# Will this change to a Trainium2 kernel pass its check?

The kernel runs 3 model parts in a row (wan, longf, mobilellm) on the 8 cores of one Trainium2 chip. It is written with Tile and Bass and kept as a source tree under src/, which a build step joins into one file. The check builds it, runs it in the instruction-level simulator with the race detector on, and compares the outputs with a reference. The source before the change passes.

## The change

~~~diff
--- a/src/wan/mod.py
+++ b/src/wan/mod.py
@@ -43,6 +43,8 @@
     nc, sb, vecs = kit.nc, kit.sb, kit.bank16(6)[:, 0:93]
     s.dve.after(s.pe, s.pe.did(nc.tensor.transpose(vecs, sb["vec_rows"][:, :], sb["ident"][0:93, 0:93])))
     s.dve.did(nc.vector.tensor_copy(sb["vecs"][:], vecs))
+    s.dve.after(s.dve)
+    s.dve.did(nc.vector.tensor_scalar(out=sb["vecs"][:, 12:24], in0=sb["vecs"][:, 12:24], scalar1=1.0, scalar2=None, op0=ALU.add))
     s.finish(s.dve, sb["vecs"], kit.ps[3])
     s.finish(s.pe, sb["vec_rows"], sb["ident"])
 def first(kit, s):
@@ -60,11 +62,10 @@
     return gather(kit, [rows(kit, "mod_a")], "R p f -> S (R p) f")
 def apply_first(kit, s, psum):
     nc, sb = kit.nc, kit.sb
-    add_up(kit, s, sb["mod_a_rows"][:, 0, :], psum)
-    s.dve.after(s.pe)
-    s.dve.did(nc.vector.tensor_tensor(out=sb["mod"][:, 0:24], in0=psum, in1=sb["vecs"][:, 0:24], op=ALU.add))
-    s.dve.after(s.dve)
-    return s.dve.did(nc.vector.tensor_scalar(out=sb["mod"][:, 12:24], in0=sb["mod"][:, 12:24], scalar1=1.0, scalar2=None, op0=ALU.add))
+    nc.tensor.matmul(psum, lhsT=sb["mod_a_rows"][:, 0, :], rhs=sb["halves"][:], start=True, stop=False)
+    s.act.after(s.pe, s.pe.did(nc.tensor.matmul(psum, lhsT=sb["ident_f"][:], rhs=sb["vecs"][:, 0:24], start=False, stop=True)))
+    s.finish(s.pe, sb["vecs"])
+    return s.act.did(nc.scalar.activation(sb["mod"][:, 0:24], psum, ACT.Copy))
 def second(kit, s, cols, half):
     partial(kit, s, ["w_mod_b0", "w_mod_b1", "w_mod_b2"], 1, range(12 * half, 12 * half + 12), cols, half == 1)
 def second_out(kit, s, cols, psum):
--- a/src/wan/norm.py
+++ b/src/wan/norm.py
@@ -14,92 +14,88 @@
         s.load("load_d", kit.sb[name], half(kit.sb[name], kit.ins[f"wan_{name}"], pid % 2, 0, 4), engine)
 def tile(kit, i):
     return kit.sb[f"x_half{i // 2}"][:, i % 2, :]
+class Measure:
+    def __init__(self, kit, s):
+        self.kit, self.s, self.roots = kit, s, {}
+        self.st = [kit.sb["ln_stat"][:, 21 * i:21 * i + 21] for i in range(C.TILES)]
+    def look(self, i):
+        for c in range(3):
+            stats(self.s, tile(self.kit, i), self.st[i], c, 3)
+        self.seen = moments(self.s, self.st[i], 3)
+        return self.seen
+    def root(self, i, seen):
+        self.s.act.after(self.s.dve, seen)
+        self.roots[i] = rsqrt(self.s, self.st[i][:, 20:21], self.st[i][:, 19:20], "eps6")
+    def divide(self, i):
+        self.s.dve.after(self.s.act, self.roots[i])
+        normalize(self.s, tile(self.kit, i), tile(self.kit, i), self.st[i][:, 18:19], self.st[i][:, 20:21])
+    def divide_by_act(self, i):
+        nc, (act, dve), mean, rstd = self.kit.nc, (self.s.act, self.s.dve), self.st[i][:, 18:19], self.st[i][:, 20:21]
+        dve.after(act, self.roots[i])
+        act.after(dve, dve.did(nc.vector.tensor_scalar(out=mean, in0=mean, scalar1=rstd, scalar2=-1.0, op0=ALU.mult, op1=ALU.mult)))
+        act.did(nc.scalar.activation(tile(self.kit, i), tile(self.kit, i), ACT.Identity, scale=rstd, bias=mean))
 def measure(kit):
     nc, sb = kit.nc, kit.sb
     with mod.spread_first(kit):
         with section(kit, "wan modulation a, norm") as s:
-            act, dve = s.act, s.dve
-            st = [sb["ln_stat"][:, 21 * i:21 * i + 21] for i in range(C.TILES)]
-            ends = {}
-            def look(i, other=None):
-                for c in range(3):
-                    stats(s, tile(kit, i), st[i], c, 3)
-                    if c == 0 and other is not None:
-                        mean, rstd = st[other][:, 18:19], st[other][:, 20:21]
-                        dve.after(act, ends[other])
-                        act.after(dve, dve.did(nc.vector.tensor_scalar(out=mean, in0=mean, scalar1=rstd, scalar2=-1.0, op0=ALU.mult, op1=ALU.mult)))
-                        act.did(nc.scalar.activation(tile(kit, other), tile(kit, other), ACT.Identity, scale=rstd, bias=mean))
-                moments(s, st[i], 3)
-                act.after(dve)
-                rsqrt(s, st[i][:, 20:21], st[i][:, 19:20], "eps6")
-                ends[i] = act.n
-            def divide(i):
-                dve.after(act, ends[i])
-                normalize(s, tile(kit, i), tile(kit, i), st[i][:, 18:19], st[i][:, 20:21])
+            x = Measure(kit, s)
             mod.condition(kit, s)
             nc.scalar.preload_act_table_set(EXP_SET)
             warm(kit, s, 2, 8)
-            look(0)
-            look(1, 0)
+            x.root(0, x.look(0))
+            seen = x.look(1)
+            x.divide_by_act(0)
+            x.root(1, seen)
             mod.vectors(kit, s)
             mod.first(kit, s)
-            s.sp.after(dve)
+            s.sp.after(s.dve)
             s.prefetch(2)
             load_rope(kit, s, nc.sync, kit.pid_sp)
             s.load("load_b", sb["mem"], [(sb["mem"][:], kit.ins["wan_mem"][:, :])])
             consts.load_pick(kit, s, nc.sync, kit.pid_sp)
-            look(2, 1)
-            s.finish(act, sb["x_half0"])
-            look(3)
-            divide(2)
-            divide(3)
-            s.finish(dve, sb["x_half1"])
-            s.finish(act, sb["ln_stat"], sb["eps6"])
+            x.divide_by_act(1)
+            s.finish(s.dve, sb["ln_stat"])
+            s.finish(s.act, sb["x_half0"], sb["ln_stat"], sb["eps6"])
             s.finish(s.pe, sb["heat"], kit.ps[1])
 class Turned:
     def __init__(self, kit, s):
-        self.kit, self.s, self.turned, self.emptied = kit, s, {}, {}
+        self.kit, self.s, self.turned, self.emptied, self.free = kit, s, {}, {}, {}
     def begin(self):
         kit, s = self.kit, self.s
-        warm(kit, s, 4, 14)
+        warm(kit, s, 4, 8)
         ready = mod.apply_first(kit, s, kit.bank(7)[:, 0:24])
-        s.act.after(s.dve, ready)
-        s.dve.after(s.dve, ready)
-        s.refill(s.dve, ready, "w_cq1")
+        self.free[7] = (s.act, ready)
+        s.refill(s.act, ready, "w_cq1")
+        return ready
+    def bank(self, b, k):
+        return 4 + k % 4 if b else k % 8
     def psum(self, b, k):
-        return self.kit.bank16(4 * b + k % 4)[:, 0:256]
+        return self.kit.bank16(self.bank(b, k))[:, 0:256]
     def turn(self, b, k):
         kit, pe = self.kit, self.s.pe
-        if k >= 4:
-            pe.after(*self.emptied[b, k - 4])
+        if self.bank(b, k) in self.free:
+            pe.after(*self.free[self.bank(b, k)])
         for a in range(2):
             last = kit.nc.tensor.transpose(self.psum(b, k)[:, a * 128:(a + 1) * 128], tile(kit, 2 * b + a)[:, k * 128:(k + 1) * 128], kit.sb["ident"][:])
         self.turned[b, k] = pe.did(last)
-    def modulate(self, b, k):
-        nc, sb, line, p = self.kit.nc, self.kit.sb, self.s.act if (k % 5 in (0, 2) if b else k < 8) else self.s.dve, self.psum(b, k)
+    def modulate(self, b, k, line):
+        nc, sb, p = self.kit.nc, self.kit.sb, self.psum(b, k)
         scale, shift, out = sb["mod"][:, 12 + k:13 + k], sb["mod"][:, k:k + 1], sb[f"h_t{b}"][:, k, :]
         line.after(self.s.pe, self.turned[b, k])
         if line is self.s.dve:
             n = line.did(nc.vector.tensor_scalar(out=out, in0=p, scalar1=scale, scalar2=shift, op0=ALU.mult, op1=ALU.add))
         else:
             n = line.did(nc.scalar.activation(out, p, ACT.Identity, scale=scale, bias=shift))
-        self.emptied[b, k] = (line, n)
-        self.s.touch(line, 4 * b + k % 4)
-    def run(self, b, ahead, step):
-        for k in range(C.KT + ahead):
-            if k < C.KT:
-                self.turn(b, k)
-                step()
-            if k >= ahead:
-                self.modulate(b, k - ahead)
+        self.emptied[b, k] = self.free[self.bank(b, k)] = (line, n)
+        self.s.touch(line, self.bank(b, k))
     def wait(self, b):
         for line in (self.s.act, self.s.dve):
             self.s.pe.after(line, max(n for (tiles, _), (by, n) in self.emptied.items() if tiles == b and by is line))
     def finish(self):
         s, sb = self.s, self.kit.sb
-        s.finish(s.pe, sb["x_half0"], sb["x_half1"], sb["ident"], sb["halves"], sb["mod_a_rows"], sb["heat"])
-        s.finish(s.dve, sb["mod"], sb["vecs"], sb["h_t0"], sb["h_t1"])
-        s.finish(s.act, sb["h_t0"], sb["h_t1"])
+        s.finish(s.pe, sb["x_half0"], sb["x_half1"], sb["ident"], sb["ident_f"], sb["halves"], sb["mod_a_rows"], sb["heat"])
+        s.finish(s.dve, sb["mod"], sb["h_t0"], sb["h_t1"], sb["x_half1"], sb["ln_stat"])
+        s.finish(s.act, sb["mod"], sb["h_t0"], sb["h_t1"], sb["ln_stat"], sb["eps6"])
 def rope_tables(kit, s):
     nc, sb = kit.nc, kit.sb
     for a in range(2):
--- a/src/wan/qkv.py
+++ b/src/wan/qkv.py
@@ -5,6 +5,7 @@
 from src.wan import config as C, memkv, mod, norm
 from src.wan.bias import bias_row
 QUERIES, KEYS = 0, 1
+BY_ACT = 7
 def project(kit, s, name, i, psum, step=lambda k: None):
     w = [s.weights(f"w_{name}{j}") for j in range(2)] if i == 0 else [kit.stream.get(f"w_{name}{j}") for j in range(2)]
     if name != "v":
@@ -53,13 +54,29 @@
     s.finish(s.dve, sb["raw"], sb["rope_a"], sb["rope_b"], sb["rot"], sb[gain], sb["cos2"], sb["sin2"])
 def queries(kit):
     with section(kit, "wan queries") as s:
-        tiles, at, left = norm.Turned(kit, s), [kit.bank(i)[:, 0:C.G] for i in range(C.TILES)], iter(range(C.KT))
+        tiles, x, at, left = norm.Turned(kit, s), norm.Measure(kit, s), [kit.bank(i)[:, 0:C.G] for i in range(C.TILES)], iter(range(C.KT))
+        act, dve = s.act, s.dve
         def turn(k):
             if k % 2 == 0 and (j := next(left, None)) is not None:
                 tiles.turn(1, j)
-                tiles.modulate(1, j)
-        tiles.begin()
-        tiles.run(0, 3, lambda: None)
+                tiles.modulate(1, j, act if j % 5 in (0, 2) else dve)
+        seen = [x.look(i) for i in (2, 3)]
+        ready = tiles.begin()
+        act.after(act, ready)
+        for k in range(8):
+            tiles.turn(0, k)
+        for k in range(BY_ACT):
+            tiles.modulate(0, k, act)
+            if k in (2, 4):
+                x.root(1 + k // 2, seen[k // 2 - 1])
+        for k in range(8, C.KT):
+            tiles.turn(0, k)
+        dve.after(act, ready)
+        for k in range(BY_ACT, C.KT):
+            tiles.modulate(0, k, dve)
+        for i in (2, 3):
+            x.divide(i)
+        s.pe.after(dve)
         for _ in range(2):
             turn(0)
         tiles.wait(0)
~~~

## Review

The change moves layer-norm work of tiles 2 and 3 into the queries section and replaces an addition on the vector engine by a matmul. Open hazards: banks reused by Turned, statistics of tiles 2 and 3. What does norm.py hold around the changed code?

~~~text
$ cat -n src/wan/norm.py | sed -n '1,62p'
1	from src.common import consts
2	from src.common.base import ACT, ALU, EXP_SET
3	from src.common.lines import section
4	from src.common.norms import moments, normalize, rsqrt, stats
5	from src.common.warm import warm
6	from src.wan import config as C, mod
7	from src.wan.tokens import half
8	def load(kit, s, piece, *queues):
9	    x = kit.sb[f"x_half{piece}"]
10	    for i, (engine, pid) in enumerate(queues):
11	        s.load(f"load_x{piece}", x, half(x, kit.ins["wan_x"], pid % 2, 2 * piece, 2)[i::len(queues)], engine)
12	def load_rope(kit, s, engine, pid):
13	    for name in ("cos", "sin"):
14	        s.load("load_d", kit.sb[name], half(kit.sb[name], kit.ins[f"wan_{name}"], pid % 2, 0, 4), engine)
15	def tile(kit, i):
16	    return kit.sb[f"x_half{i // 2}"][:, i % 2, :]
17	def measure(kit):
18	    nc, sb = kit.nc, kit.sb
19	    with mod.spread_first(kit):
20	        with section(kit, "wan modulation a, norm") as s:
21	            act, dve = s.act, s.dve
22	            st = [sb["ln_stat"][:, 21 * i:21 * i + 21] for i in range(C.TILES)]
23	            ends = {}
24	            def look(i, other=None):
25	                for c in range(3):
26	                    stats(s, tile(kit, i), st[i], c, 3)
27	                    if c == 0 and other is not None:
28	                        mean, rstd = st[other][:, 18:19], st[other][:, 20:21]
29	                        dve.after(act, ends[other])
30	                        act.after(dve, dve.did(nc.vector.tensor_scalar(out=mean, in0=mean, scalar1=rstd, scalar2=-1.0, op0=ALU.mult, op1=ALU.mult)))
31	                        act.did(nc.scalar.activation(tile(kit, other), tile(kit, other), ACT.Identity, scale=rstd, bias=mean))
32	                moments(s, st[i], 3)
33	                act.after(dve)
34	                rsqrt(s, st[i][:, 20:21], st[i][:, 19:20], "eps6")
35	                ends[i] = act.n
36	            def divide(i):
37	                dve.after(act, ends[i])
38	                normalize(s, tile(kit, i), tile(kit, i), st[i][:, 18:19], st[i][:, 20:21])
39	            mod.condition(kit, s)
40	            nc.scalar.preload_act_table_set(EXP_SET)
41	            warm(kit, s, 2, 8)
42	            look(0)
43	            look(1, 0)
44	            mod.vectors(kit, s)
45	            mod.first(kit, s)
46	            s.sp.after(dve)
47	            s.prefetch(2)
48	            load_rope(kit, s, nc.sync, kit.pid_sp)
49	            s.load("load_b", sb["mem"], [(sb["mem"][:], kit.ins["wan_mem"][:, :])])
50	            consts.load_pick(kit, s, nc.sync, kit.pid_sp)
51	            look(2, 1)
52	            s.finish(act, sb["x_half0"])
53	            look(3)
54	            divide(2)
55	            divide(3)
56	            s.finish(dve, sb["x_half1"])
57	            s.finish(act, sb["ln_stat"], sb["eps6"])
58	            s.finish(s.pe, sb["heat"], kit.ps[1])
59	class Turned:
60	    def __init__(self, kit, s):
61	        self.kit, self.s, self.turned, self.emptied = kit, s, {}, {}
62	    def begin(self):
~~~

norm.py and the change show that banks 4*b + k%4 become bank 4+k%4 for b=1 and k%8 for b=0, and that x_half1 loses its reader in measure. Where does the source name the section helper, its line class and its finish, touch, refill and after methods?

~~~text
$ grep -rnE 'def (section|finish|touch|refill|after|did|load|drop|hold|prefetch|weights|bank|bank16|gather)\b|^class ' src
src/wan/down.py:33:class Own:
src/wan/down.py:55:    def drop(self, first=0, end=5):
src/wan/down.py:58:    def finish(self):
src/wan/norm.py:8:def load(kit, s, piece, *queues):
src/wan/norm.py:59:class Turned:
src/wan/norm.py:98:    def finish(self):
src/wan/bias.py:3:def load(kit, s):
src/wan/cross.py:6:class Cross:
src/wan/wide.py:3:class Wide:
src/wan/wide.py:27:    def drop(self, hold=False, first=0):
src/wan/up.py:14:        def weights(m):
src/wan/attention.py:23:class Gates:
src/mobilellm/project.py:4:class Tiles:
src/mobilellm/project.py:87:    def finish(self):
src/mobilellm/enter.py:6:def load(kit, s, engine):
src/mobilellm/hidden.py:6:class Hidden:
src/common/base.py:17:class Kit:
src/common/base.py:21:    def bank(self, b):
src/common/base.py:25:    def bank16(self, b):
src/common/arena.py:38:class Arena:
src/common/lines.py:2:class Line:
src/common/lines.py:5:    def did(self, inst, by=1):
src/common/lines.py:9:    def after(self, line, n=None):
src/common/lines.py:11:class Section:
src/common/lines.py:17:    def finish(self, line, *tensors, n=None):
src/common/lines.py:21:    def touch(self, line, *banks):
src/common/lines.py:24:    def load(self, group, tensor, parts, engine=None, reads=()):
src/common/lines.py:32:    def weights(self, name, line=None):
src/common/lines.py:38:    def drop(self, name, line=None, n=None, hold=False):
src/common/lines.py:46:    def refill(self, line=None, n=None, upto=None, pace=None):
src/common/lines.py:57:    def prefetch(self, count, engine=None):
src/common/lines.py:81:def section(kit, name):
src/common/stream.py:4:class Load:
src/common/stream.py:21:class Stream:
src/common/exchange.py:23:def gather(kit, pairs, pattern, wholes=(), sends=None, ahead=False):
src/common/attend.py:3:class Part:
src/common/attend.py:7:class Unit:
src/common/attend.py:16:class Attend:
src/common/attend.py:158:    def finish(self, *read):
src/longf/down.py:7:class Down:
(45 lines in all)
~~~

The grep pointed to src/common/lines.py for the sync machinery. How do did, after, finish, touch and refill set waits and records there?

~~~text
$ cat -n src/common/lines.py | sed -n '1,80p'
1	from contextlib import contextmanager
2	class Line:
3	    def __init__(self, engine, sem):
4	        self.engine, self.sem, self.n = engine, sem, 0
5	    def did(self, inst, by=1):
6	        inst.then_inc(self.sem, by)
7	        self.n += by
8	        return self.n
9	    def after(self, line, n=None):
10	        self.engine.wait_ge(line.sem, line.n if n is None else n)
11	class Section:
12	    def __init__(self, kit):
13	        nc, sem = kit.nc, kit.sems
14	        self.kit, self.done, self.loaded, self.read, self.groups, self.touched, self.recent = kit, {}, {}, {}, {}, {}, []
15	        self.pe, self.dve, self.act = Line(nc.tensor, sem["pe"]), Line(nc.vector, sem["dve"]), Line(nc.scalar, sem["act"])
16	        self.pool, self.sp = Line(nc.gpsimd, sem["pool"]), Line(nc.sync, sem["sp"])
17	    def finish(self, line, *tensors, n=None):
18	        self.done.setdefault((line.sem, line.n if n is None else n), []).extend(t[:] for t in tensors)
19	    def claim(self, line, *tensors):
20	        line.engine.clobber_nop([line.engine.lower_ap(t[:]) for t in tensors])
21	    def touch(self, line, *banks):
22	        for bank in banks:
23	            self.touched[line.sem, bank // 2] = line.n
24	    def load(self, group, tensor, parts, engine=None, reads=()):
25	        engine = engine or self.kit.nc.sync
26	        sem = self.kit.sems[group]
27	        entry = self.groups.setdefault(group, [sem, 0, []])
28	        for dst, src in parts:
29	            engine.dma_start(out=dst, in_=src).then_inc(sem, 16)
30	            entry[1] += 16
31	        entry[2] += [tensor, *reads]
32	    def weights(self, name, line=None):
33	        stream = self.kit.stream
34	        slot = stream.slot(name)
35	        if slot in self.loaded:
36	            (line or self.pe).engine.wait_ge(stream.sems[slot], self.loaded[slot])
37	        return stream.get(name)
38	    def drop(self, name, line=None, n=None, hold=False):
39	        stream, line = self.kit.stream, line or self.pe
40	        self.read[stream.slot(name)] = (line, line.n if n is None else n)
41	        stream.release(name)
42	        if not hold:
43	            self.refill()
44	    def release(self, name):
45	        self.kit.stream.release(name)
46	    def refill(self, line=None, n=None, upto=None, pace=None):
47	        stream = self.kit.stream
48	        if line:
49	            self.sp.after(line, n)
50	        while (slot := stream.free(upto)) is not None:
51	            if slot in self.read:
52	                self.sp.after(*self.read[slot])
53	            if pace and len(self.recent) >= pace:
54	                self.sp.engine.wait_ge(*self.recent[-pace])
55	            self.loaded[slot] = stream.issue(self.loaded.get(slot, 0))
56	            self.recent.append((stream.sems[slot], self.loaded[slot]))
57	    def prefetch(self, count, engine=None):
58	        stream = self.kit.stream
59	        for _ in range(count):
60	            slot = stream.free(None)
61	            self.loaded[slot] = stream.issue(engine=engine)
62	    def keep(self, *names, line=None):
63	        stream, line = self.kit.stream, line or self.pe
64	        for name in names:
65	            self.read[stream.slot(name)] = (line, line.n)
66	    def close(self):
67	        stream = self.kit.stream
68	        for slot, (line, n) in self.read.items():
69	            if slot not in self.loaded:
70	                self.finish(line, stream.slots[slot], n=n)
71	        for (sem, pair), n in self.touched.items():
72	            self.done.setdefault((sem, n), []).append(self.kit.ps[pair][:])
73	        for line in (self.pe, self.dve, self.act, self.pool, self.sp):
74	            if line.n:
75	                self.done.setdefault((line.sem, line.n), [])
76	        for sem, n, tensors in self.groups.values():
77	            self.done.setdefault((sem, n), []).extend(t[:] for t in tensors)
78	        for slot, n in self.loaded.items():
79	            self.done.setdefault((stream.sems[slot], n), []).append(stream.slots[slot][:])
80	@contextmanager
~~~

The lines showed finish tying tensors to a section's semaphore counts. Which lines of the source name the statistics tensor, vecs, eps6, x_half tiles, identity tiles and mod, so that writers and lifetimes can be listed?

~~~text
$ grep -rnE 'ln_stat|"vecs"|eps6|x_half|ident_f|"ident"|\["mod"\]|"mod"|mod_a_rows|"halves"' src
src/landing.py:5:    ("mod_a_rows",), ("sum_rows",), ("mod_b_rows", "m_r_all"),
src/wan/down.py:44:        self.added[c] = self.s.pe.did(self.kit.nc.tensor.matmul(self.banks[c], lhsT=self.kit.sb["ident"][:], rhs=other, start=False, stop=True))
src/wan/down.py:61:        self.s.finish(self.s.pe, sb["hid"], sb["ident"], sb[f"part{self.half}_oth"])
src/wan/norm.py:9:    x = kit.sb[f"x_half{piece}"]
src/wan/norm.py:16:    return kit.sb[f"x_half{i // 2}"][:, i % 2, :]
src/wan/norm.py:22:            st = [sb["ln_stat"][:, 21 * i:21 * i + 21] for i in range(C.TILES)]
src/wan/norm.py:34:                rsqrt(s, st[i][:, 20:21], st[i][:, 19:20], "eps6")
src/wan/norm.py:52:            s.finish(act, sb["x_half0"])
src/wan/norm.py:56:            s.finish(dve, sb["x_half1"])
src/wan/norm.py:57:            s.finish(act, sb["ln_stat"], sb["eps6"])
src/wan/norm.py:76:            last = kit.nc.tensor.transpose(self.psum(b, k)[:, a * 128:(a + 1) * 128], tile(kit, 2 * b + a)[:, k * 128:(k + 1) * 128], kit.sb["ident"][:])
src/wan/norm.py:80:        scale, shift, out = sb["mod"][:, 12 + k:13 + k], sb["mod"][:, k:k + 1], sb[f"h_t{b}"][:, k, :]
src/wan/norm.py:100:        s.finish(s.pe, sb["x_half0"], sb["x_half1"], sb["ident"], sb["halves"], sb["mod_a_rows"], sb["heat"])
src/wan/norm.py:101:        s.finish(s.dve, sb["mod"], sb["vecs"], sb["h_t0"], sb["h_t1"])
src/wan/query.py:41:    scaled = rsqrt(s, total, total, "eps6", 1.0 / C.D)
src/wan/query.py:53:    s.finish(act, sb["square"], sb["eps6"])
src/wan/cross.py:46:            n = dve.did(dve.engine.tensor_scalar(out=sb["diag4"][:, j, :], in0=sb["ident"][:], scalar1=inverse[:, j:j + 1], scalar2=None, op0=ALU.mult))
src/wan/cross.py:116:        s.finish(s.dve, sb["p2_t"], sb["ident"], *(sb[f"q2_t{c}"] for c in range(3)))
src/wan/cross_output.py:37:            rsqrt(s, st[:, 20:21], st[:, 19:20], "eps6")
src/wan/cross_output.py:49:                line.after(pe, pe.did(nc.tensor.transpose(p, sb["x2_h"][:, k * 128:(k + 1) * 128], sb["ident"][:])))
src/wan/cross_output.py:50:                scale, shift, out = sb["mod"][:, 48 + k:49 + k], sb["mod"][:, 36 + k:37 + k], sb[f"h2{k // 4}"][:, k % 4, :]
src/wan/cross_output.py:58:            s.finish(dve, sb["x2"], sb["x1"], sb["x2_h"], sb["stat"], sb["mod"])
src/wan/cross_output.py:59:            s.finish(act, sb["eps6"])
src/wan/cross_output.py:60:            s.finish(pe, *(sb[f"cmix{c}"] for c in range(3)), sb["x2_h"], sb["ident"], sb["heat"], *kit.ps)
src/wan/plan.py:6:    ("vec_rows", [93, 128], BF, "w_mod", "w_ln"), ("vecs", [128, 93], F32, "w_mod", "w_up"),
src/wan/plan.py:7:    ("mod_a", [128, 12], F32, "w_mod", "w_ln"), ("mod_a_row", [12, 1, 128], F32, "w_mod", "w_q"), ("mod_a_rows", [96, 1, 128], F32, "w_mod", "w_q"),
src/wan/plan.py:10:    ("mod", [128, 72], F32, "w_mod", "w_co"),
src/wan/plan.py:17:    *((f"x_half{j}", [128, 2, D], BF, "w_mod", "w_q") for j in range(2)), ("ln_stat", [128, 84], F32, "w_mod", "w_ln"), *((f"h_t{b}", [128, KT, 256], BF, "w_q", "w_qkv") for b in range(2)),
src/wan/mod.py:29:        last = nc.tensor.transpose(psum_out[:, 128 * i:128 * i + 128], cols[:, 12 * i:12 * i + 12], kit.sb["ident_f"][:])
src/wan/mod.py:33:    return s.pe.did(kit.nc.tensor.matmul(psum, lhsT=rows, rhs=kit.sb["halves"][:], start=True, stop=True))
src/wan/mod.py:44:    s.dve.after(s.pe, s.pe.did(nc.tensor.transpose(vecs, sb["vec_rows"][:, :], sb["ident"][0:93, 0:93])))
src/wan/mod.py:45:    s.dve.did(nc.vector.tensor_copy(sb["vecs"][:], vecs))
src/wan/mod.py:46:    s.finish(s.dve, sb["vecs"], kit.ps[3])
src/wan/mod.py:47:    s.finish(s.pe, sb["vec_rows"], sb["ident"])
src/wan/mod.py:55:    s.finish(s.pe, sb["cond"], sb["ident_f"])
src/wan/mod.py:63:    add_up(kit, s, sb["mod_a_rows"][:, 0, :], psum)
src/wan/mod.py:65:    s.dve.did(nc.vector.tensor_tensor(out=sb["mod"][:, 0:24], in0=psum, in1=sb["vecs"][:, 0:24], op=ALU.add))
src/wan/mod.py:67:    return s.dve.did(nc.vector.tensor_scalar(out=sb["mod"][:, 12:24], in0=sb["mod"][:, 12:24], scalar1=1.0, scalar2=None, op0=ALU.add))
src/wan/mod.py:74:    s.finish(s.pe, sb["cond"], sb["ident_f"])
src/wan/mod.py:82:        out=order(sb["mod"][:, 24:72], "t i"), in0=order(psum, "i t"), in1=order(sb["vecs"][:, 24:72], "t i"), op=ALU.add))
(84 lines in all)
~~~

plan.py line 17 gives ln_stat the span w_mod to w_ln while the change leaves plan.py alone. In which order do the stages stand, and which tensors of plan.py begin after w_ln?

~~~text
$ cat -n src/wan/plan.py | sed -n '1,75p'
1	from src.common.base import BF, F32
2	from src.wan.config import D, G, H, HALF, HEADS, HT, KT, TILES
3	STAGES = ["w_mod", "w_ln", "w_q", "w_qkv", "w_attn", "w_mix", "w_o", "w_cq", "w_cross", "w_co", "w_up", "w_down", "w_out"]
4	BUFFERS = [
5	    ("cond_row", [1, 384], BF, "w_mod", "w_ln"), ("cond", [128, 3], BF, "w_mod", "w_attn"),
6	    ("vec_rows", [93, 128], BF, "w_mod", "w_ln"), ("vecs", [128, 93], F32, "w_mod", "w_up"),
7	    ("mod_a", [128, 12], F32, "w_mod", "w_ln"), ("mod_a_row", [12, 1, 128], F32, "w_mod", "w_q"), ("mod_a_rows", [96, 1, 128], F32, "w_mod", "w_q"),
8	    ("mod_b", [128, 24], F32, "w_qkv", "w_qkv"), ("mod_b_row", [12, 2, 128], F32, "w_qkv", "w_attn"), ("mod_b_rows", [96, 2, 128], F32, "w_qkv", "w_attn"),
9	    ("gate_rows", [12, 2, 128], BF, "w_qkv", "w_attn"),
10	    ("mod", [128, 72], F32, "w_mod", "w_co"),
11	    ("mem", [128, D], BF, "w_mod", "w_qkv"), ("mem_t", [128, KT, 128], BF, "w_qkv", "w_qkv"),
12	    ("mk", [128, G], BF, "w_qkv", "w_qkv"), ("memkv", [128, 6, 128], BF, "w_qkv", "w_o"),
13	    ("memkv_all", [128, 8, 6, 128], BF, "w_qkv", "w_cross"),
14	    ("brow", [128, D], BF, "w_attn", "w_cq"), ("brow_g", [128, 768], BF, "w_mod", "w_qkv"),
15	    ("g_q", [128, G], BF, "w_mod", "w_qkv"), ("g_k", [128, G], BF, "w_mod", "w_qkv"), ("g_ck", [128, G], BF, "w_mod", "w_qkv"),
16	    ("g_cq", [128, D], BF, "w_attn", "w_cq"),
17	    *((f"x_half{j}", [128, 2, D], BF, "w_mod", "w_q") for j in range(2)), ("ln_stat", [128, 84], F32, "w_mod", "w_ln"), *((f"h_t{b}", [128, KT, 256], BF, "w_q", "w_qkv") for b in range(2)),
18	    ("cos", [128, TILES, 64], BF, "w_mod", "w_q"), ("sin", [128, TILES, 64], BF, "w_mod", "w_q"),
19	    ("cos2", [128, TILES, 64, 2], BF, "w_q", "w_qkv"), ("sin2", [128, TILES, 64, 2], BF, "w_q", "w_qkv"),
20	    ("raw", [128, 2, G], BF, "w_q", "w_qkv"), ("rope_a", [128, 2, G], BF, "w_q", "w_qkv"), ("rope_b", [128, 2, G], BF, "w_q", "w_qkv"),
21	    ("rot", [128, 2, TILES, G], BF, "w_q", "w_qkv"), ("square", [128, 512], BF, "w_q", "w_cq"),
22	    ("ssq", [128, 9], F32, "w_q", "w_qkv"), ("sum_row", [9, 128], F32, "w_qkv", "w_qkv"), ("sum_rows", [72, 128], F32, "w_qkv", "w_qkv"),
23	    ("rstd", [128, 9], F32, "w_qkv", "w_qkv"), ("stat", [128, 64], F32, "w_o", "w_co"),
24	    ("diag8", [128, 8, 128], BF, "w_qkv", "w_qkv"), ("diag4", [128, 4, 128], BF, "w_o", "w_cross"), ("diag_m", [128, 128], BF, "w_qkv", "w_qkv"),
25	    *((f"k_{o}{h}", [128, 512], BF, "w_qkv", "w_attn") for h in range(HEADS) for o in ("own", "oth")),
26	    ("v_own", [128, TILES, G], BF, "w_qkv", "w_attn"), ("v_oth", [128, TILES, G], BF, "w_qkv", "w_attn"),
27	    *((f"q_t{h}", [128, 512], BF, "w_qkv", "w_attn") for h in range(HEADS)),
28	    ("prob_wide", [128, 3, 1024], BF, "w_attn", "w_attn"), ("prob_t_wide", [128, 3, 1024], BF, "w_attn", "w_attn"),
29	    ("diag", [128, 3, 2, 128], BF, "w_attn", "m_attn"), ("att_stat", [128, 24], F32, "w_attn", "m_attn"),
30	    *((f"mix{h}", [128, 8, 64], BF, "w_attn", "w_mix") for h in range(3)), *((f"mix_all{h}", [128, 8, 64], BF, "w_attn", "w_o") for h in range(3)),
31	    ("x_own", [128, D], BF, "w_attn", "w_o"), ("gate2", [128, D], BF, "w_attn", "w_o"), ("gate5", [128, D], BF, "w_attn", "l_o"),
32	    ("x1", [128, D], F32, "w_o", "w_up"), ("b_co", [128, D], BF, "w_attn", "w_o"), ("b_down", [128, D], BF, "w_up", "w_up"), ("x1_b", [128, D], BF, "w_o", "w_o"), *((f"x1_t{c}", [128, 4, 128], BF, "w_o", "w_cq") for c in range(3)),
33	    ("q2", [128, D], BF, "w_o", "w_cq"), *((f"q2_t{c}", [128, 4, 128], BF, "w_o", "w_cross") for c in range(3)), ("cq", [128, 4], F32, "w_o", "w_cross"),
34	    ("p2", [128, H, 256], BF, "w_o", "w_cross"), ("p2_t", [128, 2 * H, 128], BF, "w_o", "w_cross"),
35	    *((f"cmix{c}", [128, 4, 128], BF, "w_o", "w_co") for c in range(3)), ("x2", [128, D], F32, "w_co", "l_o"),
36	    ("x2_h", [128, D], BF, "w_co", "w_co"), *((f"h2{o}{c}", [128, 4, 128], BF, "w_co", "w_up") for c in range(3) for o in ("", "_oth")),
37	    ("hid", [128, HT, 256], BF, "w_up", "l_o"), ("x2g", [128, 384], F32, "w_down", "l_o"),
38	    *((f"part{i}{o}", [128, HALF], BF, "w_down", "l_o") for i in range(2) for o in ("", "_oth")),
39	    *((f"y0_{h}", [128, HALF], BF, "w_down", "l_down") for h in ("lo", "hi")),
40	]
~~~

The span of ln_stat in plan.py is the hazard to decide. How does src/common/arena.py place tensors by span?

~~~text
$ cat -n src/common/arena.py | sed -n '1,80p'
1	from src.common.base import BF, F32, U8, nbytes
2	ARENA_BYTES = 206 * 1024
3	RING_SLOTS, SLOT_BYTES = 20, 6144
4	PAD = 64
5	FAR = 5
6	def round_up(n):
7	    return (n + PAD - 1) // PAD * PAD
8	def plan(rows, stages, base):
9	    for far in range(FAR, 0, -1):
10	        out = place(rows, stages, base, far)
11	        if not isinstance(out, str):
12	            return out
13	    raise AssertionError(out)
14	def place(rows, stages, base, far):
15	    at = {s: i for i, s in enumerate(stages)}
16	    size_of = lambda r: round_up(nbytes(r[1], r[2]))
17	    life = lambda r: at[r[4]] - at[r[3]] + 1
18	    todo = sorted(rows, key=lambda r: (life(r) < len(stages), -life(r) * size_of(r), r[0]))
19	    placed, out = [], {}
20	    for name, shape, dtype, first, last in todo:
21	        lo, hi, size = at[first], at[last], round_up(nbytes(shape, dtype))
22	        assert lo <= hi and name not in out, name
23	        best = None
24	        for offset in sorted({0, *(o + s for o, s, _, _ in placed), *(o - size for o, _, _, _ in placed)}):
25	            if offset < 0 or offset + size > base:
26	                continue
27	            gap = far
28	            for o, s, a, b in placed:
29	                if o < offset + size and offset < o + s:
30	                    gap = min(gap, a - hi if a > hi else lo - b)
31	            if gap > 0 and (best is None or gap > best[0]):
32	                best = (gap, offset)
33	        if not best:
34	            return f"{name}: no {size} bytes at {first}..{last}"
35	        placed.append((best[1], size, lo, hi))
36	        out[name] = (best[1], shape, dtype)
37	    return out
38	class Arena:
39	    def __init__(self, ctx, nc, rows, groups, stages):
40	        region = ctx.enter_context(nc.sbuf_tensor("arena", [128, ARENA_BYTES], U8))
41	        base = nc.lookup_mloc(region).addr
42	        self.ring = [
43	            nc.alloc_sbuf_tensor_at(f"ring{i}", [128, SLOT_BYTES // 2], BF, offset=base + i * SLOT_BYTES)
44	            for i in range(RING_SLOTS)
45	        ]
46	        at, self.of, named = RING_SLOTS * SLOT_BYTES, {}, {r[0]: r for r in rows}
47	        for group in groups:
48	            size = 0
49	            for name in group:
50	                _, shape, dtype, _, _ = named.pop(name)
51	                self.of[name] = nc.alloc_sbuf_tensor_at(name, list(shape), dtype, offset=base + at)
52	                size = max(size, round_up(nbytes(shape, dtype)))
53	            at += size
54	        for name, (offset, shape, dtype) in plan(list(named.values()), stages, ARENA_BYTES - at).items():
55	            self.of[name] = nc.alloc_sbuf_tensor_at(name, list(shape), dtype, offset=base + at + offset)
56	        self.ps = [ctx.enter_context(nc.psum_tensor(f"ps{i}", [128, 1024], F32)) for i in range(4)]
57	    def __getitem__(self, name):
58	        return self.of[name]
~~~

arena.py places the tensors outside its groups greedily, those alive in all stages first and the rest by life times size, and lets them share bytes when their stages do not overlap, so ln_stat may lie under a tensor of w_q such as h_t0. How does a section open and close in the rest of src/common/lines.py?

~~~text
$ cat -n src/common/lines.py | sed -n '80,130p'
80	@contextmanager
81	def section(kit, name):
82	    s = Section(kit)
83	    with kit.tc.tile_critical(name=name, done=s.done):
84	        yield s
85	        s.close()
~~~

The section hands its done table to tile_critical when it opens, and s.close() completes the table at the end. The placement of ln_stat against the tensors of w_q is still undecided and needs sizes: which values of D, KT, G, TILES and the other constants does src/wan/config.py give?

~~~text
$ cat -n src/wan/config.py | sed -n '1,30p'
1	T, D, H, MEM = 1024, 1536, 12, 256
2	KT, HEADS, G, TILES = 12, 3, 384, 4
3	SCALE = 0.088388348
4	HID = 2240
5	HT = 18
6	UP_BLOCKS = [(c, min(512, HID - c)) for c in range(0, HID, 512)]
7	HALF = D // 2
8	GROUPED = ("core_a", "core_b")
9	SPEC = {
10	    "wan_w_mod": (GROUPED, None), "wan_cond": (None, GROUPED), "wan_mem": ("hbm", None), "wan_w_up": (None, "hbm"), "wan_b_up": ("hbm",), "wan_w_down": ("hbm", None),
11	    **{f"wan_w_{n}": (None, GROUPED) for n in ("q", "k", "v", "ck", "cv")},
12	    **{f"wan_{n}": (GROUPED,) for n in ("b_q", "b_k", "b_v", "b_ck", "b_cv", "g_qn", "g_kn", "g_ckn")},
13	}
~~~

The constants of the wan stage are one part of the sizes. Which rows, and of what type, does src/common/consts.py list?

~~~text
$ cat -n src/common/consts.py | sed -n '1,60p'
1	import numpy as np
2	from src.common.base import ALU, BF, F32, ds
3	from src.common.lines import section
4	ROWS = [
5	    ("ident", [128, 128], BF), ("ident_f", [128, 128], F32), ("ones_sq", [128, 128], BF),
6	    ("eps6", [128, 1], F32), ("eps5", [128, 1], F32), ("pick", [72, 9], F32), ("halves", [96, 24], F32), ("heat", [128, 512], BF), ("lower", [128, 128], BF), ("upper", [128, 128], BF),
7	]
8	NEG = -(2.0 ** 100)
9	def pick_table():
10	    out = np.zeros((2, 8, 9, 9), np.float32)
11	    for t in range(2):
12	        out[t, t::2] = np.eye(9)
13	    return out.reshape(2, 72, 9)
14	def halves_table():
15	    out = np.zeros((8, 12, 2, 12), np.float32)
16	    for r in range(8):
17	        out[r, :, r % 2, :] = np.eye(12)
18	    return out.reshape(96, 24)
19	def load_halves(kit, s, engine):
20	    halves = kit.nc.inline_tensor(halves_table())
21	    s.load("load_c0", kit.sb["halves"], [(kit.sb["halves"][:], halves[:, :])], engine)
22	def load_pick(kit, s, engine, pid):
23	    table = kit.nc.inline_tensor(pick_table())
24	    s.load("load_c", kit.sb["pick"], [(kit.sb["pick"][:], table[ds(pid % 2, 1), :, :].rearrange("a r c -> (a r) c"))], engine)
25	def build(kit):
26	    nc, sb = kit.nc, kit.sb
27	    with section(kit, "constants") as s:
28	        fills = (("heat", 0.5), ("ident", 1.0), ("ident_f", 1.0), ("lower", 0.0), ("upper", 0.0), ("ones_sq", 1.0), ("eps6", 1e-6), ("eps5", 1e-5))
29	        filled = {name: s.dve.did(nc.vector.memset(sb[name][:], value)) for name, value in fills}
30	        for name, op, sign, fill in (
31	            ("ident", ALU.is_equal, 1, 0.0), ("ident_f", ALU.is_equal, 1, 0.0), ("lower", ALU.is_ge, 1, NEG), ("upper", ALU.is_ge, -1, NEG),
32	        ):
33	            s.pool.after(s.dve, filled[name])
34	            done = s.pool.did(nc.gpsimd.affine_select(
35	                out=sb[name][:], in_=sb[name][:], pattern=[[-sign, 128]], compare_op=op, fill=fill, base=0, channel_multiplier=sign))
36	            s.finish(s.pool, sb[name], n=done)
37	        for name in ("ones_sq", "heat", "eps6", "eps5"):
38	            s.finish(s.dve, sb[name], n=filled[name])
~~~

The landing groups and the length of the arena left after them decide the available bytes. Which groups does src/landing.py take out of the plan?

~~~text
$ cat -n src/landing.py | sed -n '1,40p'
1	GROUPS = (
2	    ("memkv_all", "l_x", "m_yt", "y2_all"),
3	    ("k_oth0", "l_mix_all"), ("k_oth1",), ("k_oth2",),
4	    ("v_oth", "m_mix_a_all"),
5	    ("mod_a_rows",), ("sum_rows",), ("mod_b_rows", "m_r_all"),
6	    ("mix_all0", "h2_oth0", "part0_oth", "m_mix_b_all"), ("mix_all1", "h2_oth1", "part1_oth", "m_xr"), ("mix_all2", "h2_oth2", "m_part_oth"),
7	)
~~~

The two helpers on the statistics decide what look now does in the queries section. What do stats, moments, rsqrt and normalize in src/common/norms.py issue, count and return?

~~~text
$ cat -n src/common/norms.py | sed -n '1,50p'
1	from src.common.base import ACT, ALU
2	def rsqrt(s, out, x, eps, scale=1.0):
3	    act = s.act
4	    act.did(act.engine.activation(out, x, ACT.Ln, bias=s.kit.sb[eps][0:x.shape[0], :], scale=scale))
5	    act.after(act)
6	    return act.did(act.engine.activation(out, out, ACT.Exp, scale=-0.5))
7	def rsqrt_once(s, out, x, eps, scale=1.0):
8	    return s.act.did(s.act.engine.activation(out, x, ACT.Abs_reciprocal_sqrt, bias=s.kit.sb[eps][0:x.shape[0], :], scale=scale))
9	def stats(s, x, st, c, chunks):
10	    n = x.shape[1] // chunks
11	    return s.dve.did(s.dve.engine.bn_stats(out=st[:, 6 * c:6 * c + 6], in_=x[:, c * n:(c + 1) * n]))
12	def moments(s, st, chunks):
13	    s.dve.after(s.dve)
14	    end = 6 * chunks
15	    return s.dve.did(s.dve.engine.bn_aggr(out=st[:, end:end + 2], in_=st[:, 0:end].rearrange("p (c s) -> p c s", s=6)))
16	def normalize(s, out, x, mean, rstd):
17	    return s.dve.did(s.dve.engine.tensor_scalar(out=out, in0=x, scalar1=mean, scalar2=rstd, op0=ALU.subtract, op1=ALU.mult))
~~~

Placed by hand, the greedy plan likely puts ln_stat inside h_t0, which the change makes live together. One size rule is unread: does nbytes in src/common/base.py count bytes per partition, without the first dimension?

~~~text
$ cat -n src/common/base.py | sed -n '1,40p'
1	from concourse import bass, mybir
2	BF, F32, U8 = mybir.dt.bfloat16, mybir.dt.float32, mybir.dt.uint8
3	ALU, ACT, AX = mybir.AluOpType, mybir.ActivationFunctionType, mybir.AxisListType
4	PE, DVE, SCALAR, POOL, SP = (
5	    mybir.EngineType.PE, mybir.EngineType.DVE, mybir.EngineType.Activation, mybir.EngineType.Pool, mybir.EngineType.SP,
6	)
7	CORES = 8
8	GROUPS = [list(range(CORES))]
9	EXP_SET, RSQRT_SET = "natural_log_exp_and_others", "abs_reciprocal_sqrt_and_small"
10	HEADS_FROM = 2
11	SIZE = {BF: 2, F32: 4, U8: 1}
12	def nbytes(shape, dtype):
13	    n = SIZE[dtype]
14	    for d in shape[1:]:
15	        n *= d
16	    return n
17	class Kit:
18	    def __init__(self, tc, ins, outs):
19	        self.tc, self.nc, self.ins, self.outs = tc, tc.nc, ins, outs
20	        self.sb, self.stream, self.turn, self.collected = None, None, 0, 0
21	    def bank(self, b):
22	        return self.ps[b // 2][:, (b % 2) * 512:(b % 2) * 512 + 512]
23	    def pair(self, p):
24	        return self.ps[p][:, :]
25	    def bank16(self, b):
26	        return self.bank(b).bitcast(BF)
27	def head_group(pid):
28	    return (pid + 6 - HEADS_FROM) % 6
29	def ds(start, size):
30	    return bass.ds(start, size)
~~~

base.py line 14 answers the question: nbytes multiplies shape[1:], so sizes are per partition. With these sizes the greedy placement, worked by hand with far 1, puts ln_stat inside h_t0.

## Verdict

1. The change moves look, root and divide for tiles 2 and 3 from measure into queries, but plan.py line 17 still ends ln_stat at w_ln, while h_t0 begins at w_q.
2. arena.py lines 30 to 32 let such tensors share bytes. Worked by hand, with far 1 the lowest fit is x_half1 ending at 15168, h_t0 at 15168 to 21312, cond_row at 15168 to 15936, ln_stat at 15936 to 16320: h_t0 bytes 768 to 1152.
3. Statistics of tile 2 take ln_stat bytes 168 to 252 and of tile 3 bytes 252 to 336, so h_t0 bytes 936 to 1104. Slices k=1 (512 to 1024) and k=2 (1024 to 1536) cover them.
4. Before, ln_stat was finished in measure, one section earlier. Now modulate(0, 1) and modulate(0, 2) on act wait for pe and ready; root(2) waits for seen only after k=2. Nothing in queries orders these writes with the bn_stats and bn_aggr writes on dve: data race, and the values are also overwritten.
5. Closed: banks, by free (bank 7 waits for ready); x_half1, by s.pe.after(dve); divide, by dve.after(act, roots); mod, by the waits on ready; no wait cycle found.
6. Open: Tile's boundary treatment of shared bytes, and the hand placement, which no output has printed.

Forecast: data race.

## The check

~~~text
tile_stack_wan_longf_mobilellm.py: 49 modules, 2657 lines
E   concourse.bass_interp.WorkerRaceCondition: Worker process crashed during simulation: 1 (exit code 1), 3 (exit code 1), 4 (exit code 1), 5 (exit code 1), 6 (exit code 1), 7 (exit code 1)
E   Worker 1 raised bass_rust.RaceCondition: Single-core race (core 0)
E   WRITE(timed_kernel/h_t0_166) without proper synchronization with prior op READ(timed_kernel/ln_stat_280) which is DVE instruction #26, but this WRITE is only synchronized with DVE instructions through #22.
E   Prior Instruction I-506 : DVE BNStatsAggregate wait:S[dve]>=25 out=[dt.float32@timed_kernel/ln_stat_280_set+60:[[84, 128], [1, 2]]] in=[dt.float32@timed_kernel/ln_stat_280_set+42:[[84, 128], [1, 18]]]  update:S[dve]++1 layer=timed_kernel
E   Current Instruction I-576 : ACT Activation wait:S[pe]>=7 out=[dt.bfloat16@timed_kernel/h_t0_166_set+256:[[3072, 128], [1, 256]]] in=[dt.bfloat16@ps0_set+1024:[[2048, 128], [1, 256]], dt.float32@timed_kernel/mod_214_set+1:[[72, 128], [1, 1]], dt.float32@timed_kernel/mod_214_set+13:[[72, 128], [1, 1]], 0] func=ActivationFunctionType.Identity  update:S[act]++1 layer=timed_kernel
E   Prior READ AP: PhysicalAccessPattern(ap=[[84, 128], [1, 18]], offset=42, dtype=dt.float32, dynamic_ap_info=None, memref='timed_kernel/ln_stat_280', memsetref='timed_kernel/ln_stat_280_set', shape_register=None, bass_ap=None)
E   Current WRITE AP: PhysicalAccessPattern(ap=[[3072, 128], [1, 256]], offset=256, dtype=dt.bfloat16, dynamic_ap_info=None, memref='timed_kernel/h_t0_166', memsetref='timed_kernel/h_t0_166_set', shape_register=None, bass_ap=None)
E   Shadow view of prior READ:148
E   Shadow view of current WRITE:209
E   Prior Instruction Traceback:
E     File "test_sim_stack_wan_longf_mobilellm.py", line 1161, in test_tile_stack_wan_longf_mobilellm
E       _rtest()
E     File "test_sim_stack_wan_longf_mobilellm.py", line 867, in test_tile_stack_wan_longf_mobilellm
E       _ret = tile_stack_wan_longf_mobilellm_kernel(tc, ins, outs)
E     File "src/main.py:7, in tile_stack_wan_longf_mobilellm_kernel
E       schedule__run(tc, ins, outs)
E     File "src/schedule.py:99, in schedule__run
E       schedule__wan_layer(kit, y0)
E     File "src/schedule.py:38, in schedule__wan_layer
E       wan_qkv__queries(kit)
E     File "src/wan/qkv.py:63, in wan_qkv__queries
E       seen = [x.look(i) for i in (2, 3)]
E     File "src/wan/norm.py:24, in look
E       self.seen = common_norms__moments(self.s, self.st[i], 3)
E     File "src/common/norms.py:15, in common_norms__moments
E       return s.dve.did(s.dve.engine.bn_aggr(out=st[:, end:end + 2], in_=st[:, 0:end].rearrange("p (c s) -> p c s", s=6)))
E   Current Instruction Traceback:
E     File "test_sim_stack_wan_longf_mobilellm.py", line 1161, in test_tile_stack_wan_longf_mobilellm
E       _rtest()
E     File "test_sim_stack_wan_longf_mobilellm.py", line 867, in test_tile_stack_wan_longf_mobilellm
E       _ret = tile_stack_wan_longf_mobilellm_kernel(tc, ins, outs)
E     File "src/main.py:7, in tile_stack_wan_longf_mobilellm_kernel
E       schedule__run(tc, ins, outs)
E     File "src/schedule.py:99, in schedule__run
E       schedule__wan_layer(kit, y0)
E     File "src/schedule.py:38, in schedule__wan_layer
E       wan_qkv__queries(kit)
E     File "src/wan/qkv.py:69, in wan_qkv__queries
E       tiles.modulate(0, k, act)
E     File "src/wan/norm.py:88, in modulate
E       n = line.did(nc.scalar.activation(out, p, common_base__ACT.Identity, scale=scale, bias=shift))
E   caused by RuntimeError: in instruction I-576: OpDebugInfo(OpDebugInfoData { op_name: None, tensorizer_id: None, filename: Some("tile_stack_wan_longf_mobilellm.py"), lineno: Some(2298), bass_funcname: Some("wan_norm__Turned.modulate"), kernel_name: Some("test_tile_stack_wan_longf_mobilellm:timed_kernel"), 
E   (The other workers' errors are in this exception's `raised`, and on stderr.)
1 failed
~~~

## Finding the cause

The run answered the question: a RaceCondition between the bn_aggr read of ln_stat and the act write of h_t0 at element 256, slice k=1, as the placement by hand had it. The patch extends ln_stat to w_q. Does the kernel pass once the two tensors no longer share bytes?

The message names the write of h_t0 by act (I-576, elements 256 to 511, bytes 512 to 1023, modulate(0, 1)) against the read of ln_stat by bn_aggr on dve (I-506, elements 42 to 59, bytes 168 to 239, look(2)). Both tensors lie on the same bytes because plan.py line 17 ends ln_stat at w_ln and starts h_t0 at w_q, and arena.py lines 30 to 32 let such lives share bytes. The change's line seen = [x.look(i) for i in (2, 3)] in queries carries ln_stat into w_q. There act waits for S[pe]>=7 and knows dve instructions through #22, while bn_aggr is #26. A wait alone would not do, since root and divide read the statistics after h_t0 slices 1 and 2 are written.

~~~diff
--- a/src/wan/plan.py
+++ b/src/wan/plan.py
@@ -14,7 +14,7 @@
     ("brow", [128, D], BF, "w_attn", "w_cq"), ("brow_g", [128, 768], BF, "w_mod", "w_qkv"),
     ("g_q", [128, G], BF, "w_mod", "w_qkv"), ("g_k", [128, G], BF, "w_mod", "w_qkv"), ("g_ck", [128, G], BF, "w_mod", "w_qkv"),
     ("g_cq", [128, D], BF, "w_attn", "w_cq"),
-    *((f"x_half{j}", [128, 2, D], BF, "w_mod", "w_q") for j in range(2)), ("ln_stat", [128, 84], F32, "w_mod", "w_ln"), *((f"h_t{b}", [128, KT, 256], BF, "w_q", "w_qkv") for b in range(2)),
+    *((f"x_half{j}", [128, 2, D], BF, "w_mod", "w_q") for j in range(2)), ("ln_stat", [128, 84], F32, "w_mod", "w_q"), *((f"h_t{b}", [128, KT, 256], BF, "w_q", "w_qkv") for b in range(2)),
     ("cos", [128, TILES, 64], BF, "w_mod", "w_q"), ("sin", [128, TILES, 64], BF, "w_mod", "w_q"),
     ("cos2", [128, TILES, 64, 2], BF, "w_q", "w_qkv"), ("sin2", [128, TILES, 64, 2], BF, "w_q", "w_qkv"),
     ("raw", [128, 2, G], BF, "w_q", "w_qkv"), ("rope_a", [128, 2, G], BF, "w_q", "w_qkv"), ("rope_b", [128, 2, G], BF, "w_q", "w_qkv"),
~~~

The check likely passes. With ln_stat alive through w_q, the placement may not put it on h_t0 or on any other tensor of w_q, and 384 bytes likely still find room, so the order of dve, act and pe in queries stays as the change wrote it and the outputs likely match the reference.

~~~text
tile_stack_wan_longf_mobilellm.py: 49 modules, 2657 lines
Relative error of output 0 in the simulator: 2.553e-03
Relative error of output 1 in the simulator: 5.174e-03
Relative error of output 2 in the simulator: 6.191e-03
1 passed
~~~

## Why

The change moves the statistics, rsqrt and division of tiles 2 and 3 from measure into queries, but src/wan/plan.py still ends ln_stat at w_ln while h_t0 begins at w_q. src/common/arena.py lets planned tensors whose stages do not overlap share bytes. The run raised RaceCondition: act's write of h_t0 in modulate(0, 1) conflicted with the bn_aggr read of ln_stat in look(2), DVE instruction #26, while the write was synchronized with DVE through #22 only. Extending ln_stat to w_q, with no other edit, made the check pass. No run printed the offsets or showed what later reads of ln_stat would have found. In these runs, ln_stat used in queries but planned to end at w_ln raced with h_t0; used in measure alone with w_ln, or also in queries with w_q, it passed.

Read before the verdict: src/wan/norm.py:1-62, src/common/lines.py:1-80, src/wan/plan.py:1-75, src/common/arena.py:1-80, src/common/lines.py:80-130, src/wan/config.py:1-30, src/common/consts.py:1-60, src/landing.py:1-40, src/common/norms.py:1-50, src/common/base.py:1-40.
